# Will this change to a Trainium2 kernel pass its check?

The kernel runs 3 model parts in a row (unet, mamba780, pythia1b) on the 8 cores of one Trainium2 chip. It is written with Tile and Bass and kept as a source tree under src/, which a build step joins into one file. The check builds it, runs it in the instruction-level simulator with the race detector on, and compares the outputs with a reference. The source before the change passes.

## The change

~~~diff
--- a/src/common/consts.py
+++ b/src/common/consts.py
@@ -44,5 +44,7 @@
     v.tensor_reduce(m["sel4"], m["identf"].rearrange("p (g k) -> p k g", g=4), AX.X, ALU.add).then_inc(s.dve)
     v.wait_ge(s.dve, n.dve + 10)
     v.tensor_copy(m["sel4b"], m["sel4"]).then_inc(s.dve)
-    return n._replace(dve=n.dve + 11, pool=n.pool + 11)
+    v.wait_ge(s.pool, n.pool + 10)
+    v.tensor_copy(m["trib"], m["tri"]).then_inc(s.dve)
+    return n._replace(dve=n.dve + 12, pool=n.pool + 11)
 
--- a/src/mamba/config.py
+++ b/src/mamba/config.py
@@ -11,5 +11,5 @@
 }
 GA, GO, TV, TP = 0, 12, 15, 27
 ORDER = (2, 0, 1)
-PG, Z, DT, U, WO, END = 33, 39, 45, 51, 57, 58
+PG, Z, DT, U, WO, END = 34, 40, 46, 52, 58, 59
 
--- a/src/mamba/plan.py
+++ b/src/mamba/plan.py
@@ -2,6 +2,7 @@
 D = 168064
 S = 5120
 V = 69824
+C = 209312
 ROWS = [
     ("mz", 51200, (128, 12, 392), BF16, U_IN, M_PROJ),
     ("mu", 60608, (128, 12, 384), BF16, U_IN, M_PROJ),
@@ -37,6 +38,8 @@
     ("elr", S + 960, (128, 3, 6), F32, M_PROJ, M_SSD),
     ("dte", S + 1056, (128, 3, 6), F32, M_PROJ, M_SSD),
     ("ec", S + 1152, (128, 3, 6), F32, M_PROJ, M_SSD),
+    ("dAb", C, (128, 2, 18), BF16, M_PROJ, M_SSD),
+    ("trib", C + 96, (128, 128), BF16, U_IN, M_SSD),
     ("vT", S + 1312, (128, 3, 384), BF16, M_PROJ, M_SSD),
     ("vdt", S + 3616, (128, 3, 384), BF16, M_PROJ, M_SSD),
     ("vs", S + 5920, (128, 3, 384), BF16, M_PROJ, M_SSD),
@@ -49,9 +52,9 @@
     ("ys", V + 4352, (128, 3, 400), BF16, M_SSD, M_SSD),
     ("Y2", 40960, (128, 8, 386), BF16, M_PROJ, M_OUT),
     ("Y0", D + 12288, (128, 8, 386), BF16, M_SSD, M_OUT),
-    ("Y1", 60608, (128, 8, 386), BF16, M_SSD, M_OUT),
-    ("xres", 66784, (128, 3, 192), BF16, M_SSD, M_OUT),
-    ("yo", 67936, (128, 3, 192), BF16, M_SSD, M_OUT),
+    ("Y1", D + 18464, (128, 8, 386), BF16, M_SSD, M_OUT),
+    ("xres", C + 352, (128, 3, 192), BF16, M_SSD, M_OUT),
+    ("yo", C + 1504, (128, 3, 192), BF16, M_SSD, M_OUT),
     ("Z2", 27648, (128, 8, 192), BF16, M_OUT, P_LN),
     ("Z0", 30720, (128, 8, 192), BF16, M_OUT, P_LN),
     ("Z1", 0, (128, 8, 192), BF16, M_OUT, P_LN),
--- a/src/mamba/proj.py
+++ b/src/mamba/proj.py
@@ -2,7 +2,7 @@
 from src.common.kit import ACT, ALU
 from src.mamba import prenorm
 from src.mamba.config import DT, PG, U, Z
-PE_END, ACT_END, DVE_END, POOL_END = 22, 26, 29, 3
+PE_END, ACT_END, DVE_END, POOL_END = 22, 26, 32, 3
 Z_PE, Z_ACT, Z_DVE = {2: 4, 0: 6, 1: 8}, {2: 3, 0: 5, 1: 6}, {2: 2, 0: 4, 1: 5}
 Z_BANK = {2: 2, 0: 3, 1: 4}
 def weights(kit, first):
@@ -35,7 +35,9 @@
     for i, bank in enumerate(banks):
         for h in range(3):
             ps = kit.ps[bank][:, 128 * h : 128 * h + 128]
-            nc.tensor.matmul(ps, m["dA"][:, b, 3 * i + h : 3 * i + h + 1].to_broadcast([128, 128]), m["tri"], start=True, stop=False)
+            for half in range(2):
+                col = 6 * b + 3 * i + h
+                nc.tensor.matmul(ps, m["dAb"][:, half, col : col + 1].to_broadcast([128, 128]), m["trib"], start=half == 0, stop=False)
             mm = nc.tensor.matmul(ps, m["identb"], m["fence"], start=False, stop=True)
         mm.then_inc(kit.s.pe)
 def run_pe(kit, n, xg_at):
@@ -65,22 +67,23 @@
         mm = pe.matmul(kit.ps[7][:, part], m["uS"][:, 3, part], m["uS"][:, 4, part], start=True, stop=True)
     mm.then_inc(s.pe)
     turn(kit, 5, 3, (0, 1))
+    tile(kit, 1, m["mu"], 128)
     dve(7)
     flat = m["dA"].rearrange("p b h -> p (b h)")
     pe.matmul(kit.ps[6][:, 0:18], m["tri"], flat, start=True, stop=True)
     pe.matmul(kit.ps[6][:, 32:50], m["onesf"][:, 0:1].to_broadcast([128, 128]), flat, start=True, stop=True).then_inc(s.pe)
-    tile(kit, 1, m["mu"], 128)
     dve(8)
     act(3)
     conv(kit, 2, 0)
     act(6)
+    dve(11)
     decays(kit, (3, 4), 2)
     tile(kit, 0, m["mu"], 256)
     dve(12)
     conv(kit, 1, 1)
     act(21)
     turn(kit, 2, 0, (0, 1, 2))
-    dve(20)
+    dve(23)
     act(11)
     conv(kit, 5, 2)
     act(22)
@@ -98,7 +101,7 @@
         dve(Z_DVE[b])
         a.activation(m["sz"][:, b], kit.ps[Z_BANK[b]][:, 0:384], ACT.Silu, scale=m["rst"][:, b : b + 1]).then_inc(s.act)
     def by_position(group, bank, k):
-        dve(23 + 3 * k)
+        dve(26 + 3 * k)
         a.copy(m["vT"][:, :, 128 * k : 128 * k + 128], kit.psb(bank)[:, 0:384].rearrange("p (b c) -> p b c", b=3)).then_inc(s.act)
     silu_conv(5, 5, 3)
     silu_gate(2)
@@ -116,7 +119,7 @@
     pe(11)
     a.copy(m["pn"].rearrange("p b c -> p (b c)"), kit.psb(5)[:, 0:256]).then_inc(s.act)
     flat = lambda name: m[name].rearrange("p b h -> p (b h)")
-    dve(11)
+    dve(15)
     a.activation(flat("ec"), kit.ps[6][:, 32:50], ACT.Exp).then_inc(s.act)
     a.activation(flat("elr"), flat("lr"), ACT.Exp).then_inc(s.act)
     a.activation(flat("dte"), flat("dte"), ACT.Exp).then_inc(s.act)
@@ -167,17 +170,22 @@
     v.tensor_tensor(m["dA"], m["dt"], m["aneg"].unsqueeze(1).to_broadcast([128, 3, 6]), ALU.mult).then_inc(s.dve)
     scaled(9, 0, 0)
     flat = lambda name: m[name].rearrange("p b h -> p (b h)")
-    pe(12)
+    v.tensor_copy(m["dAb"][:, 0], flat("dA")).then_inc(s.dve)
+    v.wait_ge(s.dve, n.dve + 9)
+    v.tensor_tensor(flat("dx"), flat("dA"), m["dAb"][:, 0], ALU.subtract).then_inc(s.dve)
+    v.wait_ge(s.dve, n.dve + 10)
+    v.tensor_copy(m["dAb"][:, 1], flat("dx")).then_inc(s.dve)
+    scaled(12, 1, 1)
+    pe(13)
     v.tensor_copy(flat("lr"), kit.ps[6][:, 0:18]).then_inc(s.dve)
     v.tensor_scalar_mul(flat("nlr"), kit.ps[6][:, 0:18], -1.0).then_inc(s.dve)
-    v.wait_ge(s.dve, n.dve + 9)
+    v.wait_ge(s.dve, n.dve + 13)
     v.tensor_tensor(flat("dte"), kit.ps[6][:, 32:50], flat("lr"), ALU.subtract).then_inc(s.dve)
-    scaled(13, 1, 1)
     act(14)
     v.tensor_tensor(m["dte"], m["dte"], m["dt"], ALU.mult).then_inc(s.dve)
     links(kit, 2, 0, n.act + 14)
     scaled(17, 0, 2)
-    v.wait_ge(s.dve, n.dve + 13)
+    v.wait_ge(s.dve, n.dve + 16)
     factors(0, 2, 19)
     factors(1, 1, 21)
     factors(2, 5, 22)
--- a/src/pythia/config.py
+++ b/src/pythia/config.py
@@ -17,5 +17,5 @@
 }
 PARAMS = (("g_a", 16), ("b_a", 16), ("g_m", 16), ("b_m", 16), ("b_o", 16), ("b_down", 16), ("b_up", 8))
 GA, BA, GM, BM, BO, BD, BU = 0, 16, 32, 48, 64, 80, 96
-K, V, QKV, UP, OUT, DOWN, END = 32, 58, 59, 62, 66, 67, 70
+K, V, QKV, UP, OUT, DOWN, END = 32, 33, 59, 62, 66, 67, 70
 
--- a/src/schedule.py
+++ b/src/schedule.py
@@ -18,11 +18,11 @@
     mamba_weights.params(kit)
     stream.hold(kit, recv[2], 64)
     pythia_weights.cache(kit, "pK", K)
+    pythia_weights.cache(kit, "pV", V)
     pythia_weights.parameters(kit)
     stream.hold(kit, recv[2], 112)
     mamba_weights.run(kit)
     stream.hold(kit, recv[5], 48)
-    pythia_weights.cache(kit, "pV", V)
     pythia_weights.first(kit)
 def unet(kit, n):
     n = consts.build(kit, n)
--- a/src/unet/conv.py
+++ b/src/unet/conv.py
@@ -85,7 +85,7 @@
     n = groupnorm.moments(kit, n._replace(pe=n.pe + 4, act=n.act + 1, dve=at + 1), 0, 2)
     gain, shift = ((G2, B2), (G3, B3))[rnd - 1]
     n = groupnorm.affine(kit, n, m["pc"][:, gain], m["pc"][:, shift], m["aff"][:, rnd], banks[4], EPS, IDLE[rnd - 1])
-    pe_warm.warm(kit, IDLE[rnd - 1], 14)
+    pe_warm.warm(kit, IDLE[rnd - 1], 16)
     g.wait_ge(s.dve, n.dve)
     share.affine(kit, rnd)
     return n._replace(sent=n.sent + (144 if rnd == 2 else 96))
--- a/src/unet/intake.py
+++ b/src/unet/intake.py
@@ -11,25 +11,24 @@
         v.memset(ap, 0.0).then_inc(s.dve)
     nc.tensor.wait_ge(s.pool, consts.IDENT)
     nc.tensor.wait_ge(s.ring[X], 16)
-    for lo, hi, ps in ((0, 128, main), (128, 160, rem)):
+    for lo, hi, ps in ((128, 160, rem), (0, 128, main)):
         for b in range(4):
             mm = nc.tensor.transpose(ps[:, 128 * b : 128 * b + 128], m["xo"][:, b, lo:hi], m["identb"])
         mm.then_inc(s.pe)
-    for group, dst, ps in ((1, m["hs"][:, 0:512], main), (2, m["hr"], rem)):
+    for group, dst, ps in ((1, m["hr"], rem), (2, m["hs"][:, 0:512], main)):
         a.wait_ge(s.pe, n.pe + group)
         a.copy(dst, ps).then_inc(s.act)
     v.wait_ge(s.dve, n.dve + 1)
     v.wait_ge(s.act, n.act + 1)
+    v.bn_stats(m["bn"][0:32, 1, 0:6], m["hr"]).then_inc(s.dve)
+    v.wait_ge(s.act, n.act + 2)
     v.bn_stats(m["bn"][:, 0, 0:6], m["hs"][:, 0:512]).then_inc(s.dve)
-    v.wait_ge(s.act, n.act + 2)
-    v.bn_stats(m["bn"][0:32, 1, 0:6], m["hr"]).then_inc(s.dve)
-    for count, send in ((1, share.main), (2, share.rem)):
-        g.wait_ge(s.act, n.act + count)
-        for i in range(2):
-            send(kit, 0, i)
-    n = n._replace(pe=n.pe + 2, act=n.act + 2, dve=n.dve + 5, sent=n.sent + 64)
-    n = groupnorm.moments(kit, n, 0, 1)
-    return groupnorm.moments(kit, n, 1, 1)
+    g.wait_ge(s.act, n.act + 2)
+    share.rem(kit, 0, 0)
+    share.main(kit, 0, 0)
+    n = n._replace(pe=n.pe + 2, act=n.act + 2, dve=n.dve + 5, sent=n.sent + 32)
+    n = groupnorm.moments(kit, n, 1, 1)
+    return groupnorm.moments(kit, n, 0, 1)
 def parameters(kit, n):
     nc, m, s = kit.nc, kit.m, kit.s
     v, k = nc.vector, len(PARAMS)
@@ -64,9 +63,11 @@
     n = groupnorm.affine(kit, n, m["pc"][:, G1], m["pc"][:, B1], m["aff"][:, 0], kit.ps[7][:, 256:264], EPS, 1)
     g.wait_ge(s.dve, n.dve)
     share.affine(kit, 0)
+    share.rem(kit, 0, 1)
+    share.main(kit, 0, 1)
     kit.core["gpsimd"] = g.partition_id()
-    n = head_parameters(kit, n._replace(sent=n.sent + 32))
-    pe_warm.warm(kit, 1, 14)
+    n = head_parameters(kit, n._replace(sent=n.sent + 64))
+    pe_warm.warm(kit, 1, 20)
     n = share.normalize(kit, n, 0)
     n = share.silu(kit, n, 0)
     g.wait_ge(s.dve, n.dve)
--- a/src/unet/weights.py
+++ b/src/unet/weights.py
@@ -22,6 +22,8 @@
 def convs(kit):
     begin(kit)
     conv(kit, "c1", C1)
+    for lane in range(3):
+        stream.hold(kit, kit.s.recv[lane], 32)
     conv(kit, "c2", C2)
 def heads(kit, name, at):
     core, loads = kit.core["sync"], []
~~~

## Review

The change moves tiles in src/mamba/plan.py, counts in src/mamba/proj.py, stream order in src/schedule.py and sends in src/unet/intake.py. What offsets, shapes and lifetimes does the plan of the mamba stage give before the change?

~~~text
$ cat -n src/mamba/plan.py | sed -n '1,58p'
1	from src.common.arena import BF16, F32, M_OUT, M_PRE, M_PROJ, M_SSD, P_LN, U_AT, U_IN, U_O
2	D = 168064
3	S = 5120
4	V = 69824
5	ROWS = [
6	    ("mz", 51200, (128, 12, 392), BF16, U_IN, M_PROJ),
7	    ("mu", 60608, (128, 12, 384), BF16, U_IN, M_PROJ),
8	    ("mpg", V, (128, 12, 256), BF16, U_IN, M_PROJ),
9	    ("mwo", 76928, (128, 24, 192), BF16, U_IN, M_OUT),
10	    ("G0", 30720, (128, 10, 512), BF16, U_O, M_SSD),
11	    ("y0n", D, (128, 4, 1536), BF16, M_SSD, M_OUT),
12	    ("xg", D + 12288, (128, 12, 384), BF16, M_PRE, M_PROJ),
13	    ("up", D + 21504, (128, 5, 388), BF16, M_PROJ, M_PROJ),
14	    ("uS", D + 25408, (128, 5, 384), BF16, M_PROJ, M_SSD),
15	    ("sz", D + 29248, (128, 3, 384), BF16, M_PROJ, M_SSD),
16	    ("rbc", D + 31552, (128, 384), F32, M_PRE, M_PROJ),
17	    ("t1", D + 33088, (128, 384), F32, M_SSD, M_SSD),
18	    ("yb", D + 34624, (128, 384), BF16, M_SSD, M_SSD),
19	    ("sqb", 40960, (128, 10, 384), BF16, M_PRE, M_PRE),
20	    ("dup", D, (128, 384), BF16, M_PRE, M_PRE),
21	    ("dg", 0, (128, 20, 128), BF16, M_PRE, M_PROJ),
22	    ("mrows", 50560, (128, 128), BF16, U_IN, M_PRE),
23	    ("pm", S, (128, 36), F32, M_PRE, M_SSD),
24	    ("rst", S + 160, (128, 3), F32, M_PRE, M_PROJ),
25	    ("mrs", S + 192, (128, 3, 2), F32, M_OUT, M_OUT),
26	    ("dtb", 50816, (128, 6), BF16, U_IN, M_PROJ),
27	    ("alog", 50848, (128, 6), BF16, U_IN, M_PROJ),
28	    ("skp", 50880, (128, 6), BF16, U_IN, M_SSD),
29	    ("aneg", S + 320, (128, 6), F32, M_PRE, M_PROJ),
30	    ("wts", S + 352, (128, 10), BF16, M_PRE, M_PRE),
31	    ("dx", S + 384, (128, 3, 6), F32, M_PROJ, M_PROJ),
32	    ("dl", S + 480, (128, 3, 6), F32, M_PROJ, M_PROJ),
33	    ("dt", S + 576, (128, 3, 6), F32, M_PROJ, M_SSD),
34	    ("dA", S + 672, (128, 3, 6), F32, M_PROJ, M_SSD),
35	    ("lr", S + 768, (128, 3, 6), F32, M_PROJ, M_SSD),
36	    ("nlr", S + 864, (128, 3, 6), F32, M_PROJ, M_SSD),
37	    ("elr", S + 960, (128, 3, 6), F32, M_PROJ, M_SSD),
38	    ("dte", S + 1056, (128, 3, 6), F32, M_PROJ, M_SSD),
39	    ("ec", S + 1152, (128, 3, 6), F32, M_PROJ, M_SSD),
40	    ("vT", S + 1312, (128, 3, 384), BF16, M_PROJ, M_SSD),
41	    ("vdt", S + 3616, (128, 3, 384), BF16, M_PROJ, M_SSD),
42	    ("vs", S + 5920, (128, 3, 384), BF16, M_PROJ, M_SSD),
43	    ("fd", S + 8224, (128, 6, 128), BF16, M_PROJ, M_SSD),
44	    ("lk", 47136, (128, 2, 6, 128), BF16, M_PROJ, M_SSD),
45	    ("vde", V, (128, 2, 384), BF16, M_SSD, M_SSD),
46	    ("pn", V + 1536, (128, 2, 128), BF16, M_SSD, M_SSD),
47	    ("gT", V + 2048, (128, 3, 128), BF16, M_SSD, M_SSD),
48	    ("H", V + 2816, (128, 2, 384), BF16, M_SSD, M_SSD),
49	    ("ys", V + 4352, (128, 3, 400), BF16, M_SSD, M_SSD),
50	    ("Y2", 40960, (128, 8, 386), BF16, M_PROJ, M_OUT),
51	    ("Y0", D + 12288, (128, 8, 386), BF16, M_SSD, M_OUT),
52	    ("Y1", 60608, (128, 8, 386), BF16, M_SSD, M_OUT),
53	    ("xres", 66784, (128, 3, 192), BF16, M_SSD, M_OUT),
54	    ("yo", 67936, (128, 3, 192), BF16, M_SSD, M_OUT),
55	    ("Z2", 27648, (128, 8, 192), BF16, M_OUT, P_LN),
56	    ("Z0", 30720, (128, 8, 192), BF16, M_OUT, P_LN),
57	    ("Z1", 0, (128, 8, 192), BF16, M_OUT, P_LN),
58	]
~~~

The plan gives up D + 21504, so the moved Y1 at D + 18464 lies over xg and up. The constants matter for trib, which copies tri under a new wait on the pool count. What does src/common/consts.py place and count on the gpsimd and vector engines?

~~~text
$ cat -n src/common/consts.py | sed -n '1,47p'
1	from src.common.arena import BF16, F32, P_END, U_C2, U_IN
2	from src.common.kit import ALU, AX
3	OFF = 203616
4	ROWS = [
5	    ("identf", OFF, (128, 128), F32, U_IN, P_END),
6	    ("identb", OFF + 512, (128, 128), BF16, U_IN, P_END),
7	    ("tri", OFF + 768, (128, 128), F32, U_IN, P_END),
8	    ("fence", OFF + 1280, (128, 128), BF16, U_IN, P_END),
9	    ("ones", OFF + 1536, (128, 128), BF16, U_IN, P_END),
10	    ("onesf", OFF + 1792, (128, 32), F32, U_IN, P_END),
11	    ("sel4", OFF + 1920, (128, 32), F32, U_IN, P_END),
12	    ("sel4b", OFF + 3168, (128, 32), BF16, U_IN, P_END),
13	    ("mhalf", OFF + 2048, (128, 1), F32, U_IN, P_END),
14	    ("indm", OFF + 2080, (128, 4), F32, U_IN, U_C2),
15	    ("indr", OFF + 2112, (32, 4), F32, U_IN, U_C2),
16	    ("back", OFF + 2144, (4, 2, 128), F32, U_IN, U_C2),
17	]
18	FILLS = (("identf", 1.0), ("mhalf", -0.5), ("indm", 1.0 / 40.0), ("indr", 1.0 / 40.0), ("back", 1.0), ("tri", 1.0), ("fence", 0.0), ("ones", 1.0), ("onesf", 1.0))
19	IDENT, GROUPS = 2, 9
20	def build(kit, n):
21	    nc, m, s = kit.nc, kit.m, kit.s
22	    v, g = nc.vector, nc.gpsimd
23	    def keep(ap, pattern, base, per_partition, op=ALU.is_ge, fill=0.0):
24	        g.affine_select(ap, ap, pattern, op, fill, base=base, channel_multiplier=per_partition).then_inc(s.pool)
25	    for name, value in FILLS:
26	        v.memset(m[name], value).then_inc(s.dve)
27	    g.wait_ge(s.dve, n.dve + 1)
28	    keep(m["identf"], [[-1, 128]], 0, 1, ALU.is_equal)
29	    g.wait_ge(s.pool, n.pool + 1)
30	    g.tensor_copy(m["identb"], m["identf"]).then_inc(s.pool)
31	    g.wait_ge(s.dve, n.dve + 5)
32	    keep(m["indm"], [[-40, 4]], 0, 1)
33	    keep(m["indr"], [[1, 4]], -3, 0)
34	    keep(m["back"][:, 0], [[1, 128]], 0, -40)
35	    keep(m["back"][:, 1], [[0, 128]], -3, 1)
36	    g.wait_ge(s.pool, n.pool + 6)
37	    keep(m["indm"], [[40, 4]], 39, -1)
38	    keep(m["back"][:, 0], [[-1, 128]], 39, 40)
39	    keep(m["back"][:, 1], [[-1, 128]], 31, 0)
40	    g.wait_ge(s.dve, n.dve + 7)
41	    keep(m["tri"], [[1, 128]], 0, -1)
42	    keep(m["fence"], [[1, 128]], 0, -1, fill=-1e30)
43	    v.wait_ge(s.pool, n.pool + 1)
44	    v.tensor_reduce(m["sel4"], m["identf"].rearrange("p (g k) -> p k g", g=4), AX.X, ALU.add).then_inc(s.dve)
45	    v.wait_ge(s.dve, n.dve + 10)
46	    v.tensor_copy(m["sel4b"], m["sel4"]).then_inc(s.dve)
47	    return n._replace(dve=n.dve + 11, pool=n.pool + 11)
~~~

The count changes in the mamba projection have to be worked through line by line. What do lines 1 to 80 of src/mamba/proj.py show of the tensor engine stream?

~~~text
$ cat -n src/mamba/proj.py | sed -n '1,80p'
1	from src.common import exchange
2	from src.common.kit import ACT, ALU
3	from src.mamba import prenorm
4	from src.mamba.config import DT, PG, U, Z
5	PE_END, ACT_END, DVE_END, POOL_END = 22, 26, 29, 3
6	Z_PE, Z_ACT, Z_DVE = {2: 4, 0: 6, 1: 8}, {2: 3, 0: 5, 1: 6}, {2: 2, 0: 4, 1: 5}
7	Z_BANK = {2: 2, 0: 3, 1: 4}
8	def weights(kit, first):
9	    for load in range(first, first + 6):
10	        kit.nc.tensor.wait_ge(kit.s.ring[load % 8], 16 * (load // 8 + 1))
11	def tile(kit, bank, w, lo, xg_at=None):
12	    nc, m, s = kit.nc, kit.m, kit.s
13	    for t in range(12):
14	        if xg_at is not None:
15	            nc.tensor.wait_ge(s.dve, xg_at + t)
16	        mm = nc.tensor.matmul(kit.ps[bank][:, 0:384], w[:, t, lo : lo + 128], m["xg"][:, t], start=t == 0, stop=t == 11)
17	    mm.then_inc(s.pe)
18	def gate(kit, b):
19	    nc, m = kit.nc, kit.m
20	    for t in range(12):
21	        mm = nc.tensor.matmul(kit.ps[Z_BANK[b]][:, 0:390], m["xg"][:, t, 128 * b : 128 * b + 128], m["mz"][:, t, 0:390], start=t == 0, stop=t == 11)
22	    mm.then_inc(kit.s.pe)
23	def conv(kit, bank, k):
24	    nc, m = kit.nc, kit.m
25	    for j in range(4):
26	        mm = nc.tensor.matmul(kit.ps[bank][:, 0:384], m["dg"][:, 4 * k + j], m["up"][:, k, j : j + 384], start=j == 0, stop=j == 3)
27	    mm.then_inc(kit.s.pe)
28	def turn(kit, bank, k, chunks):
29	    nc, m = kit.nc, kit.m
30	    for i, b in enumerate(chunks):
31	        mm = nc.tensor.transpose(kit.psb(bank)[:, 128 * i : 128 * i + 128], m["uS"][:, k, 128 * b : 128 * b + 128], m["identb"])
32	    mm.then_inc(kit.s.pe)
33	def decays(kit, banks, b):
34	    nc, m = kit.nc, kit.m
35	    for i, bank in enumerate(banks):
36	        for h in range(3):
37	            ps = kit.ps[bank][:, 128 * h : 128 * h + 128]
38	            nc.tensor.matmul(ps, m["dA"][:, b, 3 * i + h : 3 * i + h + 1].to_broadcast([128, 128]), m["tri"], start=True, stop=False)
39	            mm = nc.tensor.matmul(ps, m["identb"], m["fence"], start=False, stop=True)
40	        mm.then_inc(kit.s.pe)
41	def run_pe(kit, n, xg_at):
42	    nc, m, s = kit.nc, kit.m, kit.s
43	    pe = nc.tensor
44	    act, dve = (lambda k: pe.wait_ge(s.act, n.act + k)), (lambda k: pe.wait_ge(s.dve, n.dve + k))
45	    weights(kit, PG)
46	    act(0)
47	    tile(kit, 0, m["mpg"], 0, xg_at)
48	    prenorm.row(kit, n._replace(pe=n.pe + 1))
49	    tile(kit, 1, m["mpg"], 128)
50	    weights(kit, Z)
51	    weights(kit, DT)
52	    gate(kit, 2)
53	    dve(1)
54	    conv(kit, 5, 3)
55	    gate(kit, 0)
56	    dve(3)
57	    act(1)
58	    conv(kit, 6, 4)
59	    gate(kit, 1)
60	    weights(kit, U)
61	    tile(kit, 0, m["mu"], 0)
62	    act(4)
63	    for b in range(3):
64	        part = slice(128 * b, 128 * b + 128)
65	        mm = pe.matmul(kit.ps[7][:, part], m["uS"][:, 3, part], m["uS"][:, 4, part], start=True, stop=True)
66	    mm.then_inc(s.pe)
67	    turn(kit, 5, 3, (0, 1))
68	    dve(7)
69	    flat = m["dA"].rearrange("p b h -> p (b h)")
70	    pe.matmul(kit.ps[6][:, 0:18], m["tri"], flat, start=True, stop=True)
71	    pe.matmul(kit.ps[6][:, 32:50], m["onesf"][:, 0:1].to_broadcast([128, 128]), flat, start=True, stop=True).then_inc(s.pe)
72	    tile(kit, 1, m["mu"], 128)
73	    dve(8)
74	    act(3)
75	    conv(kit, 2, 0)
76	    act(6)
77	    decays(kit, (3, 4), 2)
78	    tile(kit, 0, m["mu"], 256)
79	    dve(12)
80	    conv(kit, 1, 1)
~~~

The second part of the same file carries the scalar stream and the start of the vector stream; of the scalar stream's waits on the vector count, the change raises the one in by_position by three and dve(11) by four. Which instruction raises which count on lines 81 to 160 of src/mamba/proj.py?

~~~text
$ cat -n src/mamba/proj.py | sed -n '81,160p'
81	    act(21)
82	    turn(kit, 2, 0, (0, 1, 2))
83	    dve(20)
84	    act(11)
85	    conv(kit, 5, 2)
86	    act(22)
87	    turn(kit, 1, 1, (0, 1, 2))
88	    act(24)
89	    turn(kit, 5, 2, (0, 1, 2))
90	def run_act(kit, n):
91	    nc, m, s = kit.nc, kit.m, kit.s
92	    a = nc.scalar
93	    pe, dve = (lambda k: a.wait_ge(s.pe, n.pe + k)), (lambda k: a.wait_ge(s.dve, n.dve + k))
94	    def silu_conv(group, bank, k):
95	        pe(group)
96	        a.activation(m["uS"][:, k], kit.ps[bank][:, 0:384], ACT.Silu).then_inc(s.act)
97	    def silu_gate(b):
98	        dve(Z_DVE[b])
99	        a.activation(m["sz"][:, b], kit.ps[Z_BANK[b]][:, 0:384], ACT.Silu, scale=m["rst"][:, b : b + 1]).then_inc(s.act)
100	    def by_position(group, bank, k):
101	        dve(23 + 3 * k)
102	        a.copy(m["vT"][:, :, 128 * k : 128 * k + 128], kit.psb(bank)[:, 0:384].rearrange("p (b c) -> p b c", b=3)).then_inc(s.act)
103	    silu_conv(5, 5, 3)
104	    silu_gate(2)
105	    silu_conv(7, 6, 4)
106	    silu_gate(0)
107	    silu_gate(1)
108	    dve(5)
109	    a.activation(m["dl"], m["dx"], ACT.Abs).then_inc(s.act)
110	    a.wait_ge(s.act, n.act + 7)
111	    a.activation(m["dl"], m["dl"], ACT.Exp, scale=-1.0).then_inc(s.act)
112	    a.wait_ge(s.act, n.act + 8)
113	    a.activation(m["dl"], m["dl"], ACT.Ln, bias=1.0).then_inc(s.act)
114	    pe(10)
115	    a.copy(m["gT"].rearrange("p b t -> p (b t)"), kit.ps[7][:, 0:384]).then_inc(s.act)
116	    pe(11)
117	    a.copy(m["pn"].rearrange("p b c -> p (b c)"), kit.psb(5)[:, 0:256]).then_inc(s.act)
118	    flat = lambda name: m[name].rearrange("p b h -> p (b h)")
119	    dve(11)
120	    a.activation(flat("ec"), kit.ps[6][:, 32:50], ACT.Exp).then_inc(s.act)
121	    a.activation(flat("elr"), flat("lr"), ACT.Exp).then_inc(s.act)
122	    a.activation(flat("dte"), flat("dte"), ACT.Exp).then_inc(s.act)
123	    fades(kit, n, 2, (15, 16), (3, 4))
124	    silu_conv(14, 2, 0)
125	    silu_conv(18, 1, 1)
126	    by_position(19, 2, 0)
127	    silu_conv(20, 5, 2)
128	    by_position(21, 1, 1)
129	    by_position(22, 5, 2)
130	def fades(kit, n, b, groups, banks):
131	    a, m, s = kit.nc.scalar, kit.m, kit.s
132	    for i in range(2):
133	        a.wait_ge(s.pe, n.pe + groups[i])
134	        for h in range(3):
135	            bias = m["nlr"][:, b, 3 * i + h : 3 * i + h + 1]
136	            a.activation(m["fd"][:, 3 * i + h], kit.ps[banks[i]][:, 128 * h : 128 * h + 128], ACT.Exp, bias=bias).then_inc(s.act)
137	def links(kit, b, slot, act):
138	    v, m, s = kit.nc.vector, kit.m, kit.s
139	    for h in range(6):
140	        v.wait_ge(s.act, act + 1 + h)
141	        v.tensor_tensor(m["lk"][:, slot, h], m["fd"][:, h], m["gT"][:, b], ALU.mult).then_inc(s.dve)
142	def run_dve(kit, n):
143	    nc, m, s = kit.nc, kit.m, kit.s
144	    v = nc.vector
145	    pe, act = (lambda k: v.wait_ge(s.pe, n.pe + k)), (lambda k: v.wait_ge(s.act, n.act + k))
146	    def scaled(group, bank, k):
147	        pe(group)
148	        v.tensor_tensor(m["up"][:, k, 3:387], kit.ps[bank][:, 0:384], m["rbc"], ALU.mult).then_inc(s.dve)
149	    def step(b):
150	        pe(Z_PE[b])
151	        v.scalar_tensor_tensor(m["dx"][:, b], kit.ps[Z_BANK[b]][:, 384:390], m["rst"][:, b : b + 1], m["dtb"], ALU.mult, ALU.add).then_inc(s.dve)
152	    def factors(k, bank, group):
153	        pe(group)
154	        for b, dst, f in ((0, m["vde"][:, 0], "dte"), (1, m["vde"][:, 1], "dte"), (2, m["vdt"][:, 2], "dt")):
155	            out = dst[:, 128 * k : 128 * k + 128].rearrange("p (h e) -> p h e", h=2)
156	            val = kit.psb(bank)[:, 128 * b : 128 * b + 128].rearrange("p (h e) -> p h e", h=2)
157	            v.tensor_tensor(out, val, m[f][:, b, 2 * k : 2 * k + 2].unsqueeze(2).to_broadcast([128, 2, 64]), ALU.mult).then_inc(s.dve)
158	    act(1)
159	    scaled(1, 0, 3)
160	    step(2)
~~~

The end of the same file holds the vector stream. What are the counts and waits on lines 161 to 199 of src/mamba/proj.py?

~~~text
$ cat -n src/mamba/proj.py | sed -n '161,199p'
161	    scaled(3, 1, 4)
162	    step(0)
163	    step(1)
164	    act(9)
165	    v.scalar_tensor_tensor(m["dt"], m["dx"], 0.0, m["dl"], ALU.max, ALU.add).then_inc(s.dve)
166	    v.wait_ge(s.dve, n.dve + 6)
167	    v.tensor_tensor(m["dA"], m["dt"], m["aneg"].unsqueeze(1).to_broadcast([128, 3, 6]), ALU.mult).then_inc(s.dve)
168	    scaled(9, 0, 0)
169	    flat = lambda name: m[name].rearrange("p b h -> p (b h)")
170	    pe(12)
171	    v.tensor_copy(flat("lr"), kit.ps[6][:, 0:18]).then_inc(s.dve)
172	    v.tensor_scalar_mul(flat("nlr"), kit.ps[6][:, 0:18], -1.0).then_inc(s.dve)
173	    v.wait_ge(s.dve, n.dve + 9)
174	    v.tensor_tensor(flat("dte"), kit.ps[6][:, 32:50], flat("lr"), ALU.subtract).then_inc(s.dve)
175	    scaled(13, 1, 1)
176	    act(14)
177	    v.tensor_tensor(m["dte"], m["dte"], m["dt"], ALU.mult).then_inc(s.dve)
178	    links(kit, 2, 0, n.act + 14)
179	    scaled(17, 0, 2)
180	    v.wait_ge(s.dve, n.dve + 13)
181	    factors(0, 2, 19)
182	    factors(1, 1, 21)
183	    factors(2, 5, 22)
184	def run_pool(kit, n):
185	    kit.nc.gpsimd.wait_ge(kit.s.pe, n.pe + 17)
186	    exchange.grant(kit, 1, [kit.m["Y2"], kit.m["Y0"], kit.m["Y1"]])
187	    for k in range(3):
188	        kit.nc.gpsimd.wait_ge(kit.s.act, n.act + (23, 25, 26)[k])
189	        skip(kit, 2, slice(128 * k, 128 * k + 128), 2 * k, 2)
190	def skip(kit, b, cols, head, count):
191	    m, f = kit.m, kit.m["skp"][:, head : head + count].unsqueeze(2).to_broadcast([128, count, 64])
192	    heads = lambda ap: ap.rearrange("p (h e) -> p h e", h=count)
193	    kit.nc.gpsimd.tensor_tensor(heads(m["vs"][:, b, cols]), heads(m["vT"][:, b, cols]), f, ALU.mult).then_inc(kit.s.pool)
194	def run(kit, n, xg_at):
195	    run_pe(kit, n, xg_at)
196	    run_act(kit, n)
197	    run_dve(kit, n)
198	    run_pool(kit, n)
199	    return n._replace(pe=n.pe + PE_END, act=n.act + ACT_END, dve=n.dve + DVE_END, pool=n.pool + POOL_END)
~~~

Open hazards: dAb copied at count 9 with no wait for dA (count 7), as printed in the change; Y1 granted at pe 17 while conv groups 18 and 20 still read up; the pV load moved up and the c2 load put behind holds. For the second hazard, who calls grant and what waits on recv lanes: which lines in src/ use recv, grant or sent?

~~~text
$ grep -rnE 'recv|grant|\.gone|s\.sent|ready' src
src/mamba/proj.py:186:    exchange.grant(kit, 1, [kit.m["Y2"], kit.m["Y0"], kit.m["Y1"]])
src/mamba/handover.py:9:        nc.tensor.wait_ge(s.recv[6], 48)
src/mamba/block.py:17:    exchange.grant(kit, 2, [m["Z2"], m["Z0"], m["Z1"]])
src/mamba/out.py:12:    v.wait_ge(s.recv[LANE[b]], GATHERED[b])
src/mamba/out.py:19:    pe.wait_ge(s.recv[LANE[b]], GATHERED[b])
src/mamba/prenorm.py:33:        engine.wait_ge(s.recv[5], 48)
src/mamba/prenorm.py:44:    v.wait_ge(s.sent, n.sent)
src/pythia/norm.py:22:        engine.wait_ge(s.recv[5], 64)
src/pythia/final.py:13:    pe.wait_ge(s.recv[0], 128)
src/pythia/attn.py:4:def project(kit, n, ready):
src/pythia/attn.py:12:        pe.wait_ge(s.dve, ready - 15 + t)
src/pythia/block.py:3:    ready = n.dve + 24
src/pythia/block.py:5:    n = attn.project(kit, n, ready)
src/pythia/block.py:7:    n = ffn.up(kit, n, ready + 16)
src/pythia/ffn.py:4:def up(kit, n, ready):
src/pythia/ffn.py:10:        pe.wait_ge(s.dve, ready - 15 + t)
src/schedule.py:15:    recv = kit.s.recv
src/schedule.py:19:    stream.hold(kit, recv[2], 64)
src/schedule.py:22:    stream.hold(kit, recv[2], 112)
src/schedule.py:24:    stream.hold(kit, recv[5], 48)
src/schedule.py:49:        exchange.grant(kit, 0, [kit.m["GP"]])
src/schedule.py:55:            g.wait_ge(s.recv[lane], count)
src/schedule.py:56:        g.wait_ge(s.sent, n.sent)
src/schedule.py:57:        g.wait_ge(s.gone, 112)
src/common/kit.py:20:        self.sent, self.gone = (tc.alloc_semaphore(n) for n in ("sent", "gone"))
src/common/kit.py:21:        self.recv = [tc.alloc_semaphore(f"recv{i}", fresh=True) for i in range(LANES)]
src/common/exchange.py:1:def grant(kit, which, bufs):
src/common/exchange.py:2:    kit.nc.gpsimd.remote_sem_update_broadcast(kit.s.credit[which], kit.s.gone, release=bufs)
src/common/exchange.py:4:    kit.nc.gpsimd.remote_dma_broadcast_einops(dst, src, remote_sem=kit.s.recv[lane], local_sem=kit.s.sent, repeat=pattern, sizes=sizes or None)
src/unet/intake.py:73:    exchange.grant(kit, 0, [m["G"]])
src/unet/output.py:9:    pe.wait_ge(s.recv[2], 128)
src/unet/output.py:10:    pe.wait_ge(s.recv[3], 16)
src/unet/output.py:24:    pe.wait_ge(s.recv[4], 16)
src/unet/output.py:33:    v.wait_ge(s.sent, n.sent)
src/unet/attn.py:114:    a.wait_ge(s.sent, n.sent)
src/unet/attn.py:155:    exchange.grant(kit, 1, [m["Gm"]])
src/unet/attn.py:159:    exchange.grant(kit, 2, [m["G0"]])
src/unet/conv.py:62:    v.wait_ge(s.sent, n.sent)
src/unet/conv.py:78:    a.wait_ge(s.sent, n.sent)
src/unet/conv.py:97:    exchange.grant(kit, 0, [kit.m["G"]])
(42 lines in all)
~~~

The block file states the order of the mamba steps and the final grant of the Z tiles. What does src/mamba/block.py call, and in which order?

~~~text
$ cat -n src/mamba/block.py | sed -n '1,21p'
1	from src.common import exchange
2	from src.mamba import handover, out, prenorm, proj, ssd
3	def run(kit, n):
4	    m, s, g = kit.m, kit.s, kit.nc.gpsimd
5	    xg_at = n.dve + 2
6	    n = prenorm.run(kit, n)
7	    n = proj.run(kit, n, xg_at)
8	    n = ssd.states(kit, n)
9	    n = ssd.chunk(kit, n, 0, n.pool)
10	    n = ssd.values(kit, n, 0)
11	    n = handover.block(kit, n, 2, (1, 2))
12	    n = ssd.chunk(kit, n, 1, n.pool - 2)
13	    n = ssd.values(kit, n, 1)
14	    for b, banks in ((0, (6, 7)), (1, (3, 4)), (3, (6, 7))):
15	        n = handover.block(kit, n, b, banks)
16	    g.wait_ge(s.pe, n.pe)
17	    exchange.grant(kit, 2, [m["Z2"], m["Z0"], m["Z1"]])
18	    n = out.run(kit, n, 2, 0)
19	    n = ssd.chunk(kit, n, 2, n.pool - 3)
20	    n = out.run(kit, n, 0, 1)
21	    return out.run(kit, n, 1, 2)
~~~

The credit semaphores guard remote writes, and the second parts of the intake sends now leave after the affine share. Which lines of src/ name credit, exchange.send or share.main, share.rem and share.affine?

~~~text
$ grep -rnE 'credit|exchange\.|share\.|LANE|remote_' src
src/mamba/proj.py:186:    exchange.grant(kit, 1, [kit.m["Y2"], kit.m["Y0"], kit.m["Y1"]])
src/mamba/block.py:17:    exchange.grant(kit, 2, [m["Z2"], m["Z0"], m["Z1"]])
src/mamba/ssd.py:6:LANE = {2: 3, 0: 4, 1: 2}
src/mamba/ssd.py:85:    g.wait_ge(s.credit[1], 32)
src/mamba/ssd.py:88:    exchange.send(kit, LANE[b], m[f"Y{b}"].bitcast(F32), ys[:, 0:386].bitcast(F32))
src/mamba/out.py:5:from src.mamba.ssd import LANE
src/mamba/out.py:7:ZLANE = {2: 5, 0: 6, 1: 7}
src/mamba/out.py:12:    v.wait_ge(s.recv[LANE[b]], GATHERED[b])
src/mamba/out.py:19:    pe.wait_ge(s.recv[LANE[b]], GATHERED[b])
src/mamba/out.py:30:    g.wait_ge(s.credit[2], 32)
src/mamba/out.py:32:    exchange.send(kit, ZLANE[b], m[f"Z{b}"], m["yo"][:, b])
src/pythia/final.py:7:    g.wait_ge(s.credit[0], 48)
src/pythia/final.py:9:    exchange.send(kit, 0, m["GP"], m["part"].rearrange("p c t -> p (c t)"))
src/schedule.py:49:        exchange.grant(kit, 0, [kit.m["GP"]])
src/common/kit.py:8:LANES = 8
src/common/kit.py:21:        self.recv = [tc.alloc_semaphore(f"recv{i}", fresh=True) for i in range(LANES)]
src/common/kit.py:22:        self.credit = [tc.alloc_semaphore(f"credit{i}", fresh=True) for i in range(3)]
src/common/exchange.py:2:    kit.nc.gpsimd.remote_sem_update_broadcast(kit.s.credit[which], kit.s.gone, release=bufs)
src/common/exchange.py:4:    kit.nc.gpsimd.remote_dma_broadcast_einops(dst, src, remote_sem=kit.s.recv[lane], local_sem=kit.s.sent, repeat=pattern, sizes=sizes or None)
src/unet/intake.py:26:    for count, send in ((1, share.main), (2, share.rem)):
src/unet/intake.py:66:    share.affine(kit, 0)
src/unet/intake.py:70:    n = share.normalize(kit, n, 0)
src/unet/intake.py:71:    n = share.silu(kit, n, 0)
src/unet/intake.py:73:    exchange.grant(kit, 0, [m["G"]])
src/unet/output.py:41:    g.wait_ge(s.credit[2], 16)
src/unet/output.py:44:        exchange.send(kit, lane, m["G0"][:, 0:8, lo:hi], m["hs"][:, lo:hi])
src/unet/output.py:46:        exchange.send_rem(kit, lane, m["G0"][:, :, lo:hi], m["hr"][:, lo:hi])
src/unet/attn.py:155:    exchange.grant(kit, 1, [m["Gm"]])
src/unet/attn.py:159:    exchange.grant(kit, 2, [m["G0"]])
src/unet/attn.py:160:    g.wait_ge(s.credit[1], 16)
src/unet/attn.py:163:        exchange.send(kit, lane, m["Gm"][:, :, lo:hi], m["hs"][:, lo:hi])
src/unet/conv.py:20:            nc.tensor.wait_ge(s.act, silu + share.chunk(t))
src/unet/conv.py:33:        nc.tensor.wait_ge(s.act, silu + share.chunk(t))
src/unet/conv.py:49:    (_, cut), _ = share.parts(rnd)
src/unet/conv.py:72:    g.wait_ge(s.credit[0], 16 * rnd)
src/unet/conv.py:74:    share.main(kit, rnd, 0)
src/unet/conv.py:76:    share.rem(kit, rnd, 0)
src/unet/conv.py:77:    share.rem(kit, rnd, 1)
src/unet/conv.py:82:    share.main(kit, rnd, 1)
src/unet/conv.py:90:    share.affine(kit, rnd)
(48 lines in all)
~~~

ssd.py line 85 waits credit[1] at 32 before sends of Y. The receiver side of Y1 is decided in src/mamba/out.py. Which waits on recv, and which engines read Y1, xres and yo, does it show?

~~~text
$ cat -n src/mamba/out.py | sed -n '1,35p'
1	from src.common import exchange
2	from src.common.kit import ALU, AX
3	from src.common.arena import F32
4	from src.mamba.config import COLS, EPS, WO
5	from src.mamba.ssd import LANE
6	GATHERED = {2: 32, 0: 32, 1: 144}
7	ZLANE = {2: 5, 0: 6, 1: 7}
8	def run(kit, n, b, bank):
9	    nc, m, s = kit.nc, kit.m, kit.s
10	    v, pe, g = nc.vector, nc.tensor, nc.gpsimd
11	    Y, r, ps = m[f"Y{b}"], m["mrs"][:, b], kit.ps[bank][:, 0:COLS]
12	    v.wait_ge(s.recv[LANE[b]], GATHERED[b])
13	    sums = Y[:, :, 384:386].bitcast(F32).rearrange("p r one -> p (r one)")
14	    v.tensor_reduce(r[:, 0:1], sums, AX.X, ALU.add).then_inc(s.dve)
15	    v.wait_ge(s.dve, n.dve + 1)
16	    v.tensor_scalar(r[:, 0:1], r[:, 0:1], 1.0 / 3072.0, EPS, ALU.mult, ALU.add).then_inc(s.dve)
17	    g.wait_ge(s.dve, n.dve + 2)
18	    g.tensor_tensor(r[:, 1:2], r[:, 0:1], m["mhalf"], ALU.pow).then_inc(s.pool)
19	    pe.wait_ge(s.recv[LANE[b]], GATHERED[b])
20	    pe.wait_ge(s.ring[WO % 8], 16 * (WO // 8 + 1))
21	    pe.wait_ge(s.dve, n.dve)
22	    pe.wait_ge(s.act, n.act)
23	    for k in range(24):
24	        lhs = Y[:, k // 3, 128 * (k % 3) : 128 * (k % 3) + 128]
25	        mm = pe.matmul(ps, lhs, m["mwo"][:, k], start=k == 0, stop=k == 23)
26	    mm.then_inc(s.pe)
27	    v.wait_ge(s.pool, n.pool + 1)
28	    v.wait_ge(s.pe, n.pe + 1)
29	    v.scalar_tensor_tensor(m["yo"][:, b], ps, r[:, 1:2], m["xres"][:, b], ALU.mult, ALU.add).then_inc(s.dve)
30	    g.wait_ge(s.credit[2], 32)
31	    g.wait_ge(s.dve, n.dve + 3)
32	    exchange.send(kit, ZLANE[b], m[f"Z{b}"], m["yo"][:, b])
33	    return n._replace(pe=n.pe + 1, dve=n.dve + 3, pool=n.pool + 1, sent=n.sent + 16)
34	def store(kit, b):
35	    kit.nc.sync.dma_start(out=kit.outs[1][128 * b : 128 * b + 128], in_=kit.m[f"Z{b}"].rearrange("p r c -> p (r c)"))
~~~

out.py lines 12 and 19 wait for the gathered Y of their own block; in block.py chunk 2 comes after that step for Y2. The intake now sends its second parts after the affine share, and the sent counts change. What are the order and counts of src/unet/intake.py before the change, with the vector, scalar and gpsimd waits?

~~~text
$ cat -n src/unet/intake.py | sed -n '1,74p'
1	from concourse import bass
2	from src.common import consts, exchange, groupnorm, params
3	from src.common import pe as pe_warm
4	from src.unet import share
5	from src.unet.config import B1, EPS, G1, HEAD_PARAMS, PARAMS, X
6	def own(kit, n):
7	    nc, m, s = kit.nc, kit.m, kit.s
8	    v, a, g = nc.vector, nc.scalar, nc.gpsimd
9	    main, rem = kit.psb(5)[:, 0:512], kit.psb(6)[0:32, 0:512]
10	    for ap in (m["mv"], m["hp"][:, :, 1:2], m["hp"][:, :, 514:515]):
11	        v.memset(ap, 0.0).then_inc(s.dve)
12	    nc.tensor.wait_ge(s.pool, consts.IDENT)
13	    nc.tensor.wait_ge(s.ring[X], 16)
14	    for lo, hi, ps in ((0, 128, main), (128, 160, rem)):
15	        for b in range(4):
16	            mm = nc.tensor.transpose(ps[:, 128 * b : 128 * b + 128], m["xo"][:, b, lo:hi], m["identb"])
17	        mm.then_inc(s.pe)
18	    for group, dst, ps in ((1, m["hs"][:, 0:512], main), (2, m["hr"], rem)):
19	        a.wait_ge(s.pe, n.pe + group)
20	        a.copy(dst, ps).then_inc(s.act)
21	    v.wait_ge(s.dve, n.dve + 1)
22	    v.wait_ge(s.act, n.act + 1)
23	    v.bn_stats(m["bn"][:, 0, 0:6], m["hs"][:, 0:512]).then_inc(s.dve)
24	    v.wait_ge(s.act, n.act + 2)
25	    v.bn_stats(m["bn"][0:32, 1, 0:6], m["hr"]).then_inc(s.dve)
26	    for count, send in ((1, share.main), (2, share.rem)):
27	        g.wait_ge(s.act, n.act + count)
28	        for i in range(2):
29	            send(kit, 0, i)
30	    n = n._replace(pe=n.pe + 2, act=n.act + 2, dve=n.dve + 5, sent=n.sent + 64)
31	    n = groupnorm.moments(kit, n, 0, 1)
32	    return groupnorm.moments(kit, n, 1, 1)
33	def parameters(kit, n):
34	    nc, m, s = kit.nc, kit.m, kit.s
35	    v, k = nc.vector, len(PARAMS)
36	    nc.tensor.wait_ge(s.par[0], 16 * k)
37	    params.turn(kit, m["urow"][:, 0:128], kit.psb(7)[:, 0:k])
38	    params.turn(kit, m["urow"][:, 128:160], kit.psb(7)[0:32, k : 2 * k]).then_inc(s.pe)
39	    v.memset(m["pc"], 0.0).then_inc(s.dve)
40	    v.wait_ge(s.dve, n.dve + 1)
41	    v.wait_ge(s.pe, n.pe + 1)
42	    v.tensor_copy(m["pc"][:, :, 0], kit.psb(7)[:, 0:k]).then_inc(s.dve)
43	    v.tensor_copy(m["pc"][0:32, :, 1], kit.psb(7)[0:32, k : 2 * k]).then_inc(s.dve)
44	    return n._replace(pe=n.pe + 1, dve=n.dve + 3)
45	def head_parameters(kit, n):
46	    nc, m, s = kit.nc, kit.m, kit.s
47	    g, core, k = nc.gpsimd, kit.core["gpsimd"], 10 * len(HEAD_PARAMS)
48	    nc.tensor.wait_ge(s.par[1], 112)
49	    nc.tensor.wait_ge(s.dve, n.dve)
50	    params.turn(kit, m["hrow"], kit.psb(7)[:, 0:k]).then_inc(s.pe)
51	    nc.vector.wait_ge(s.pe, n.pe + 1)
52	    nc.vector.tensor_copy(m["ph"], kit.psb(7)[:, 0:k]).then_inc(s.dve)
53	    g.wait_ge(s.dve, n.dve + 1)
54	    mine = m["ph"].rearrange("p (k t) -> p k t", t=10)
55	    g.tensor_copy(m["po"][:, :, 0:1], mine[:, :, bass.ds(core, 1)]).then_inc(s.pool)
56	    g.tensor_copy(m["po"][:, :, 1:2], mine[:, :, bass.ds(core // 4 + 8, 1)]).then_inc(s.pool)
57	    return n._replace(pe=n.pe + 1, dve=n.dve + 1, pool=n.pool + 2)
58	def run(kit, n):
59	    nc, m, s = kit.nc, kit.m, kit.s
60	    g = nc.gpsimd
61	    n = own(kit, n)
62	    n = parameters(kit, n)
63	    nc.tensor.wait_ge(s.pool, consts.GROUPS)
64	    n = groupnorm.affine(kit, n, m["pc"][:, G1], m["pc"][:, B1], m["aff"][:, 0], kit.ps[7][:, 256:264], EPS, 1)
65	    g.wait_ge(s.dve, n.dve)
66	    share.affine(kit, 0)
67	    kit.core["gpsimd"] = g.partition_id()
68	    n = head_parameters(kit, n._replace(sent=n.sent + 32))
69	    pe_warm.warm(kit, 1, 14)
70	    n = share.normalize(kit, n, 0)
71	    n = share.silu(kit, n, 0)
72	    g.wait_ge(s.dve, n.dve)
73	    exchange.grant(kit, 0, [m["G"]])
74	    return n
~~~

The loads of c2 now sit behind holds on recv lanes 0, 1 and 2 at 32. Which lanes and increments do the sends in src/unet/share.py use?

~~~text
$ cat -n src/unet/share.py | sed -n '1,43p'
1	from src.common import exchange
2	from src.common.kit import ACT, ALU
3	from src.unet.config import SPLIT
4	COUNT = (32, 64, 112)
5	CHUNKS = (0, 2, 4, 7, 10)
6	def parts(rnd):
7	    return (0, SPLIT[rnd]), (SPLIT[rnd], 512)
8	def chunk(t):
9	    return 1 + (t >= 2) + (t >= 4) + (t >= 7)
10	def send_main(kit, rnd, lane, dst, src):
11	    (exchange.send_woven if rnd < 2 else exchange.send)(kit, lane, dst[:, 0:8], src)
12	def send_rem(kit, rnd, lane, dst, src):
13	    if rnd < 2:
14	        exchange.send_woven(kit, lane, dst[:, 8:10], src)
15	    else:
16	        exchange.send_rem(kit, lane, dst, src)
17	def affine(kit, rnd):
18	    aff, dst = kit.m["aff"][:, rnd], kit.m["AF"][:, rnd]
19	    send_main(kit, rnd, 2, dst, aff[:, 0])
20	    send_rem(kit, rnd, 2, dst, aff[0:32, 1])
21	def main(kit, rnd, i):
22	    lo, hi = parts(rnd)[i]
23	    send_main(kit, rnd, i, kit.m["G"][:, :, lo:hi], kit.m["hs"][:, lo:hi])
24	def rem(kit, rnd, i):
25	    lo, hi = parts(rnd)[i]
26	    send_rem(kit, rnd, i, kit.m["G"][:, :, lo:hi], kit.m["hr"][:, lo:hi])
27	def normalize(kit, n, rnd):
28	    v, m, s = kit.nc.vector, kit.m, kit.s
29	    af = m["AF"][:, rnd]
30	    v.wait_ge(s.recv[2], COUNT[rnd])
31	    for i, (lo, hi) in enumerate(parts(rnd)):
32	        v.wait_ge(s.recv[i], COUNT[rnd])
33	        for t in range(10):
34	            v.tensor_scalar(m["hp"][:, t, 2 + lo : 2 + hi], m["G"][:, t, lo:hi], af[:, t, 0:1], af[:, t, 1:2], ALU.mult, ALU.add).then_inc(s.dve)
35	    return n._replace(dve=n.dve + 20)
36	def silu(kit, n, rnd):
37	    a, m, s = kit.nc.scalar, kit.m, kit.s
38	    for i, (lo, hi) in enumerate(parts(rnd)):
39	        for c in range(4):
40	            a.wait_ge(s.dve, n.dve - 20 + 10 * i + CHUNKS[c + 1])
41	            tiles = m["hp"][:, CHUNKS[c] : CHUNKS[c + 1], 2 + lo : 2 + hi]
42	            a.activation(tiles, tiles, ACT.Silu).then_inc(s.act)
43	    return n._replace(act=n.act + 8)
~~~

On the vector engine, scaled stands between dA and its copy. Which counts does src/common/groupnorm.py wait for after the reordered bn_stats, and does it wait between vector instructions?

~~~text
$ cat -n src/common/groupnorm.py | sed -n '1,36p'
1	from src.common import pe as pe_warm
2	from src.common.kit import ALU
3	def moments(kit, n, i, rows):
4	    v, s = kit.nc.vector, kit.s
5	    part = slice(0, 32) if i else slice(0, 128)
6	    mv, bn = kit.m["mv"][part, i], kit.m["bn"][part, i]
7	    v.wait_ge(s.dve, n.dve)
8	    v.bn_aggr(mv[:, 0:2], bn[:, 0 : 6 * rows]).then_inc(s.dve)
9	    v.wait_ge(s.dve, n.dve + 1)
10	    v.scalar_tensor_tensor(mv[:, 2:3], mv[:, 0:1], mv[:, 0:1], mv[:, 1:2], ALU.mult, ALU.add).then_inc(s.dve)
11	    return n._replace(dve=n.dve + 2)
12	def affine(kit, n, gain, shift, aff, ps, eps, idle):
13	    nc, m, s = kit.nc, kit.m, kit.s
14	    v, pe, gs = nc.vector, nc.tensor, m["gs"]
15	    sums, back = ps[0:4, 0:2], ps[:, 4:8]
16	    pe.wait_ge(s.dve, n.dve)
17	    pe.matmul(sums, m["indr"], m["mv"][0:32, 1, 0::2], start=True, stop=False)
18	    pe.matmul(sums, m["indm"], m["mv"][:, 0, 0::2], start=False, stop=True).then_inc(s.pe)
19	    v.wait_ge(s.pe, n.pe + 1)
20	    v.tensor_copy(gs[:, 0:2], sums).then_inc(s.dve)
21	    v.wait_ge(s.dve, n.dve + 1)
22	    v.scalar_tensor_tensor(gs[:, 2:3], gs[:, 0:1], gs[:, 0:1], gs[:, 1:2], ALU.mult, ALU.subtract, reverse1=True).then_inc(s.dve)
23	    v.wait_ge(s.dve, n.dve + 2)
24	    v.tensor_scalar(gs[:, 3:4], gs[:, 2:3], 0.0, eps, ALU.max, ALU.add).then_inc(s.dve)
25	    nc.gpsimd.wait_ge(s.dve, n.dve + 3)
26	    nc.gpsimd.tensor_tensor(gs[:, 1:2], gs[:, 3:4], m["mhalf"][0:4], ALU.pow).then_inc(s.pool)
27	    pe_warm.warm(kit, idle, 4)
28	    pe.wait_ge(s.pool, n.pool + 1)
29	    pe.matmul(back[:, 0:2], m["back"][:, 0], gs[:, 0:2], start=True, stop=True)
30	    pe.matmul(back[:, 2:4], m["back"][:, 1], gs[:, 0:2], start=True, stop=True).then_inc(s.pe)
31	    v.wait_ge(s.pe, n.pe + 2)
32	    v.tensor_tensor(aff[:, :, 0], back[:, 1::2], gain, ALU.mult).then_inc(s.dve)
33	    v.wait_ge(s.dve, n.dve + 4)
34	    for i in range(2):
35	        v.scalar_tensor_tensor(aff[:, i, 1:2], back[:, 2 * i : 2 * i + 1], aff[:, i, 0:1], shift[:, i : i + 1], ALU.mult, ALU.subtract, reverse1=True).then_inc(s.dve)
36	    return n._replace(pe=n.pe + 2, dve=n.dve + 6, pool=n.pool + 1)
~~~

groupnorm.py line 7 waits for n.dve, so the reordered bn_stats are covered; lines 9, 21, 23 and 33 wait between vector writes and reads. The release check of the Y1 grant stays unread. Does the run report a data race on dA at the new tensor_copy in src/mamba/proj.py?

## Verdict

1. The change splits dA into two BF16 halves of one tile, dAb, reorders loads and sends, and moves Y1.
2. Loads: pV takes index 33, mamba 34 to 58, pqkv stays 59; c2 waits for recv lanes 0 to 2 at 32, the value share.py line 4 gives.
3. Intake: moments waits n.dve (groupnorm.py line 7), closing the reordered bn_stats.
4. trib waits for pool 10, the tri select in consts.py line 41.
5. Y1 now lies over part of up, read by conv after the grant at pe 17. The Y1 send follows chunk 2, whose tensor work stands behind out.py line 19, the wait for gathered Y2; this likely orders it, but the release check was not read, so it stays open.
6. Vector counts: dA is 7, scaled 8, the copy into dAb half 0 is 9. The old first reader of dA, the tensor engine, waited dve(7) (proj.py line 68). The new copy has in front of it just the pe(9) wait of scaled; group 9 is issued before that dve(7), and the vector engine's own last wait is for 6. The wait for 9 comes after the copy.
7. proj.py line 173 waits for lr though nlr stands between. The detector likely reports a read of dA unordered with its write: data race.

Forecast: data race.

## The check

~~~text
tile_stack_unet_mamba780_pythia1b.py: 36 modules, 1794 lines
E   concourse.bass_interp.WorkerRaceCondition: Worker process crashed during simulation: 1 (exit code 1), 2 (exit code 1), 3 (exit code 1), 4 (exit code 1), 5 (exit code 1), 6 (exit code 1), 7 (exit code 1), 8 (exit code 1)
E   Worker 1 raised bass_rust.RaceCondition: Single-core race (core 0)
E   READ(timed_kernel/dA_170) without proper synchronization with prior op WRITE(timed_kernel/dA_170) which is DVE instruction #210, but this READ is only synchronized with DVE instructions through #209.
E   Prior Instruction I-1938 : DVE TensorTensor wait:S[dve_at]>=209 out=[dt.float32@timed_kernel/dA_170_set:[[18, 128], [1, 18]]] in=[dt.float32@timed_kernel/dt_169_set:[[18, 128], [1, 18]], dt.float32@timed_kernel/aneg_165_set:[[6, 128], [0, 3], [1, 6]]] op=AluOpType.mult  update:S[dve_at]++1 layer=timed_kernel
E   Current Instruction I-1941 : DVE TensorCopy out=[dt.bfloat16@timed_kernel/dAb_176_set:[[36, 128], [1, 18]]] in=[dt.float32@timed_kernel/dA_170_set:[[18, 128], [1, 18]]]  update:S[dve_at]++1 layer=timed_kernel
E   Prior WRITE AP: PhysicalAccessPattern(ap=[[18, 128], [1, 18]], offset=0, dtype=dt.float32, dynamic_ap_info=None, memref='timed_kernel/dA_170', memsetref='timed_kernel/dA_170_set', shape_register=None, bass_ap=None)
E   Current READ AP: PhysicalAccessPattern(ap=[[18, 128], [1, 18]], offset=0, dtype=dt.float32, dynamic_ap_info=None, memref='timed_kernel/dA_170', memsetref='timed_kernel/dA_170_set', shape_register=None, bass_ap=None)
E   Shadow view of prior WRITE:1597
E   Shadow view of current READ:1597
E   Prior Instruction Traceback:
E     File "test_sim_stack_unet_mamba780_pythia1b.py", line 1161, in test_tile_stack_unet_mamba780_pythia1b
E       _rtest()
E     File "test_sim_stack_unet_mamba780_pythia1b.py", line 867, in test_tile_stack_unet_mamba780_pythia1b
E       _ret = tile_stack_unet_mamba780_pythia1b_kernel(tc, ins, outs)
E     File "src/main.py:10, in tile_stack_unet_mamba780_pythia1b_kernel
E       schedule__run(kit)
E     File "src/schedule.py:48, in schedule__run
E       n = mamba_block__run(kit, n)
E     File "src/mamba/block.py:7, in mamba_block__run
E       n = mamba_proj__run(kit, n, xg_at)
E     File "src/mamba/proj.py:205, in mamba_proj__run
E       mamba_proj__run_dve(kit, n)
E     File "src/mamba/proj.py:170, in mamba_proj__run_dve
E       v.tensor_tensor(m["dA"], m["dt"], m["aneg"].unsqueeze(1).to_broadcast([128, 3, 6]), common_kit__ALU.mult).then_inc(s.dve)
E   Current Instruction Traceback:
E     File "test_sim_stack_unet_mamba780_pythia1b.py", line 1161, in test_tile_stack_unet_mamba780_pythia1b
E       _rtest()
E     File "test_sim_stack_unet_mamba780_pythia1b.py", line 867, in test_tile_stack_unet_mamba780_pythia1b
E       _ret = tile_stack_unet_mamba780_pythia1b_kernel(tc, ins, outs)
E     File "src/main.py:10, in tile_stack_unet_mamba780_pythia1b_kernel
E       schedule__run(kit)
E     File "src/schedule.py:48, in schedule__run
E       n = mamba_block__run(kit, n)
E     File "src/mamba/block.py:7, in mamba_block__run
E       n = mamba_proj__run(kit, n, xg_at)
E     File "src/mamba/proj.py:205, in mamba_proj__run
E       mamba_proj__run_dve(kit, n)
E     File "src/mamba/proj.py:173, in mamba_proj__run_dve
E       v.tensor_copy(m["dAb"][:, 0], flat("dA")).then_inc(s.dve)
E   caused by RuntimeError: in instruction I-1941: OpDebugInfo(OpDebugInfoData { op_name: None, tensorizer_id: None, filename: Some("tile_stack_unet_mamba780_pythia1b.py"), lineno: Some(503), bass_funcname: Some("mamba_proj__run_dve"), kernel_name: Some("test_tile_stack_unet_mamba780_pythia1b:timed_kernel"), 
E   (The other workers' errors are in this exception's `raised`, and on stderr.)
1 failed
~~~

## Finding the cause

The run answered yes: the detector names the copy I-1941 reading dA, synchronised with vector instructions through 209 while the write is 210. A one-line wait on the vector count goes in front of the copy. Does the check then pass, or does the Y1 move, left open by the unread release check, raise a message of its own?

The message names a READ of dA by the vector TensorCopy I-1941 (src/mamba/proj.py line 173), not ordered behind the WRITE of dA, vector instruction 210 (line 170). In run_dve the dA product is the seventh vector increment, scaled(9, 0, 0) the eighth and the new copy the ninth. The product itself waited for count 6, which the message prints as dve_at >= 209, and no wait for count 7 follows. The wait pe(9) inside scaled brings none, since the tensor engine issues group 9 ahead of its dve(7). Before the change the tensor engine was first to read dA, behind that dve(7). The added line that copies flat("dA") into half 0 of dAb set it off.

~~~diff
--- a/src/mamba/proj.py
+++ b/src/mamba/proj.py
@@ -170,6 +170,7 @@
     v.tensor_tensor(m["dA"], m["dt"], m["aneg"].unsqueeze(1).to_broadcast([128, 3, 6]), ALU.mult).then_inc(s.dve)
     scaled(9, 0, 0)
     flat = lambda name: m[name].rearrange("p b h -> p (b h)")
+    v.wait_ge(s.dve, n.dve + 7)
     v.tensor_copy(m["dAb"][:, 0], flat("dA")).then_inc(s.dve)
     v.wait_ge(s.dve, n.dve + 9)
     v.tensor_tensor(flat("dx"), flat("dA"), m["dAb"][:, 0], ALU.subtract).then_inc(s.dve)
~~~

The copy then knows vector count 7, so the message on dA should go away, and no count moves. The check likely passes; what could still stop it is the Y1 move over up, where the grant at pe 17 precedes the conv reads of groups 18 and 20.

~~~text
tile_stack_unet_mamba780_pythia1b.py: 36 modules, 1795 lines
E   concourse.bass_interp.WorkerRaceCondition: Worker process crashed during simulation: 1 (exit code 1), 3 (exit code 1), 4 (exit code 1), 5 (exit code 1), 6 (exit code 1), 7 (exit code 1), 8 (exit code 1)
E   Worker 1 raised bass_rust.RaceCondition: Single-core race (core 0)
E   WRITE(timed_kernel/pdC_204) without proper synchronization with prior op READ(timed_kernel/Y1_190) which is DVE instruction #284, but this WRITE is only synchronized with DVE instructions through #283. The current op is SDMA packets on HWDGE queue of SP (qSPDynamicHW) engines 0,1,2,3,4,5,6,7,8,9,10,11,12,13,14,15 (#97 on engine 0).
E   Prior Instruction I-2345 : DVE TensorReduce wait:S[recv2]>=144 out=[dt.float32@timed_kernel/mrs_161_set+2:[[6, 128], [1, 1]]] in=[dt.float32@timed_kernel/Y1_190_set+192:[[1544, 128], [193, 8]]] op=AluOpType.add axis=AxisListType.X  update:S[dve_at]++1 layer=timed_kernel
E   Current Instruction I-2389 :  SP DMACopy wait:S[ring5]>=128 out=[dt.bfloat16@timed_kernel/pdC_204_set:[[10240, 128], [2048, 5], [1, 2048]]] in=[dt.bfloat16@pythia1b_w_down_set+786432:[[2048, 128], [262144, 5], [1, 2048]]] queue=qSPDynamicHW mode=Copy oob_is_err=True cce_op=AluOpType.bypass single_packet=False ant_dge_precooked=True  update:S[ring5]+=16 layer=timed_kernel
E   Prior READ AP: PhysicalAccessPattern(ap=[[1544, 128], [193, 8]], offset=192, dtype=dt.float32, dynamic_ap_info=None, memref='timed_kernel/Y1_190', memsetref='timed_kernel/Y1_190_set', shape_register=None, bass_ap=None)
E   Current WRITE AP: PhysicalAccessPattern(ap=[[10240, 128], [2048, 5], [1, 2048]], offset=0, dtype=dt.bfloat16, dynamic_ap_info=None, memref='timed_kernel/pdC_204', memsetref='timed_kernel/pdC_204_set', shape_register=None, bass_ap=None)
E   Shadow view of prior READ:1992
E   Shadow view of current WRITE:2255
E   Prior Instruction Traceback:
E     File "test_sim_stack_unet_mamba780_pythia1b.py", line 1161, in test_tile_stack_unet_mamba780_pythia1b
E       _rtest()
E     File "test_sim_stack_unet_mamba780_pythia1b.py", line 867, in test_tile_stack_unet_mamba780_pythia1b
E       _ret = tile_stack_unet_mamba780_pythia1b_kernel(tc, ins, outs)
E     File "src/main.py:10, in tile_stack_unet_mamba780_pythia1b_kernel
E       schedule__run(kit)
E     File "src/schedule.py:48, in schedule__run
E       n = mamba_block__run(kit, n)
E     File "src/mamba/block.py:21, in mamba_block__run
E       return mamba_out__run(kit, n, 1, 2)
E     File "src/mamba/out.py:14, in mamba_out__run
E       v.tensor_reduce(r[:, 0:1], sums, common_kit__AX.X, common_kit__ALU.add).then_inc(s.dve)
E   Current Instruction Traceback:
E     File "test_sim_stack_unet_mamba780_pythia1b.py", line 1161, in test_tile_stack_unet_mamba780_pythia1b
E       _rtest()
E     File "test_sim_stack_unet_mamba780_pythia1b.py", line 867, in test_tile_stack_unet_mamba780_pythia1b
E       _ret = tile_stack_unet_mamba780_pythia1b_kernel(tc, ins, outs)
E     File "src/main.py:10, in tile_stack_unet_mamba780_pythia1b_kernel
E       schedule__run(kit)
E     File "src/schedule.py:52, in schedule__run
E       pythia_weights__rest(kit, "pdC", at)
E     File "src/pythia/weights.py:16, in pythia_weights__rest
E       return common_stream__issue(kit, at, [(m[name], src[name])])
E     File "src/common/stream.py:10, in common_stream__issue
E       q.dma_start(out=dst, in_=src).then_inc(ring[i % common_kit__RING], 16)
E   caused by RuntimeError: in instruction I-2389: OpDebugInfo(OpDebugInfoData { op_name: None, tensorizer_id: None, filename: Some("tile_stack_unet_mamba780_pythia1b.py"), lineno: Some(161), bass_funcname: Some("common_stream__issue"), kernel_name: Some("test_tile_stack_unet_mamba780_pythia1b:timed_kernel"), 
E   (The other workers' errors are in this exception's `raised`, and on stderr.)
1 failed
~~~

The message on dA is gone, so that wait served, and the Y1 move did raise its own: the pdC load, 180352 to 200832, now lies over Y1, 186528 to 192704. Does a vector hold in front of the pdC load order it behind the reduce of Y1, and does the check pass then?

The message names the WRITE of pdC by the sync queue (src/schedule.py line 52), not ordered behind the READ of Y1 by the vector TensorReduce 284 (src/mamba/out.py line 14); the load knows vector instructions through 283. The hold on s.pe at schedule.py line 50 brings what the tensor engine knew: in out.run for b = 1 it waits for s.dve at the entry count n.dve (out.py line 21), so the reduce, entry count plus one, is not covered. The matmul reads of Y1 are. The change set it off by moving Y1 from 60608 to D + 18464 = 186528; pdC begins at 180352 and holds 5 * 2048 * 2 = 20480 bytes. out.run raises the vector count by three, so the reduce is n.dve - 2 after block.run.

~~~diff
--- a/src/schedule.py
+++ b/src/schedule.py
@@ -49,6 +49,7 @@
         exchange.grant(kit, 0, [kit.m["GP"]])
         stream.hold(kit, s.pe, n.pe)
         at = pythia_weights.rest(kit, "pdA", at)
+        stream.hold(kit, s.dve, n.dve - 2)
         pythia_weights.rest(kit, "pdC", at)
         n = pythia_block.run(kit, n)
         for lane, count in ((6, 64), (5, 64), (7, 16), (0, 128)):
~~~

The sync queue then waits for the reduce of Y1 before it loads pdC, so this race should go away. The reduce does not need pdC, so no cycle of waits likely arises. The check likely passes.

~~~text
tile_stack_unet_mamba780_pythia1b.py: 36 modules, 1796 lines
Relative error of output 0 in the simulator: 3.719e-03
Relative error of output 1 in the simulator: 5.310e-03
Relative error of output 2 in the simulator: 6.141e-03
1 passed
~~~

The fix was run again with one part left out at a time (lines of the changed kernel):
- src/mamba/proj.py:173: needed; without it: E   concourse.bass_interp.WorkerRaceCondition: Worker process crashed during simulation: 1 (exit code 1), 2 (exit code 1), 3 (exit code 1), 4 (exit code 1), 5 (exit code 1), 6 (exit code 1), 7 (exit c
- src/schedule.py:52: needed; without it: E   concourse.bass_interp.WorkerRaceCondition: Worker process crashed during simulation: 1 (exit code 1), 2 (exit code 1), 4 (exit code 1), 5 (exit code 1), 6 (exit code 1), 7 (exit code 1), 8 (exit c

## Why

The changed kernel held two data races. In src/mamba/proj.py the new vector copy into dAb read dA, written by vector instruction 210, while synchronised through 209. With a wait for n.dve + 7 that message went away, and the next run named the pdC load on the sync queue: it wrote over Y1, moved to 186528, synchronised through vector instruction 283, while the TensorReduce reading Y1 was 284. A hold for n.dve - 2 in src/schedule.py then let the check pass; without either wait a WorkerRaceCondition came back.

The verdict was right; the first try slipped in weighing the moved Y1 against up alone, since Y1 also lies over pdC, 180352 to 200832.

In these runs, an access synchronised one vector instruction short of the conflicting one was reported, and a wait reaching that instruction's count held.

Read before the verdict: src/mamba/plan.py:1-58, src/common/consts.py:1-47, src/mamba/proj.py:1-80, src/mamba/proj.py:81-160, src/mamba/proj.py:161-199, src/mamba/block.py:1-21, src/mamba/out.py:1-35, src/unet/intake.py:1-74, src/unet/share.py:1-43, src/common/groupnorm.py:1-36.
